# Will this change to a Trainium2 kernel pass its check?

The kernel runs 3 model parts in a row (gpt2xl, stablelm, starcoder3) on the 8 cores of one Trainium2 chip. It is written with Tile and Bass and kept as a source tree under src/, which a build step joins into one file. The check builds it, runs it in the instruction-level simulator with the race detector on, and compares the outputs with a reference. The source before the change passes.

## The change

~~~diff
--- a/src/schedule.py
+++ b/src/schedule.py
@@ -84,9 +84,10 @@
     exchanges.send_y0(m, x)
 def ahead(m, x):
     low, high = m.bank[0:4], m.bank[4:8]
-    block(m, x, 5, high, lambda s: project3.load(m, s))
+    block(m, x, 5, high)
     with section(m, "ahead") as s:
         ready = ahead2.hidden(m, s, m.bank[0:3])
+        project3.load(m, s, ready[0])
         first = ahead2.down(m, s, 0, (m.bank[3], m.bank[4]), ready)
         second = ahead2.down(m, s, 1, (m.bank[5], m.bank[6]), ready)
         first(s)
@@ -95,9 +96,9 @@
         second(s)
     enter3.gather_parts(m, x, 1)
     block(m, x, 2, low, lambda s: (enter3.selectors(m, s), down2.select(m, s, m.hid2, slice(64, 192))))
-    m.todo.add(hidden2.units(m, m.bank[5:8]))
+    block(m, x, 3, high)
+    m.todo.add(hidden2.units(m, m.bank[5:8]) + down2.units(m, (m.bank[7], m.bank[5], m.bank[6])))
 def starcoder3_enter(m, x):
-    low, high = m.bank[0:4], m.bank[4:8]
     with section(m, "rows3") as s:
         mark = enter3.sums(m, s, m.bank[4])
         m.todo.fill(s)
@@ -110,23 +111,35 @@
         m.todo.flush(s)
     project3.scatter(m, x)
     down2.scatter_a(m, x)
-    block(m, x, 3, high)
-    block(m, x, 4, low)
+    block(m, x, 4, m.bank[0:4])
+    with section(m, "finish_b") as s:
+        keys3.load(m, s, m.V3, "v_past")
+        weights(m, s, [(m.wo3, "starcoder3_w_o")])
+        m.todo.fill(s, 5)
+        finish.run(m, s, (2, 3, 4, 5), m.bank[0:4], c1.CHUNKS)
+        m.todo.fill(s, 3)
+        m.todo.flush(s)
+    exchanges.gather_rest(m, x)
+    with section(m, "own3") as s:
+        m.todo.fill(s, 3)
+        enter3.own_columns(m, s)
+        m.stream.load(s, m.bo3w, [(m.bo3w, m.ins["starcoder3_b_o"][None, :].partition_broadcast(24))])
+    down2.scatter_b(m, x, 0)
+    with section(m, "down2") as s:
+        m.todo.fill(s)
+        m.todo.flush(s)
+    down2.scatter_b(m, x, 1)
 def starcoder3_attend(m, x):
     past, new = m.bank[1:3], m.bank[3]
     with section(m, "scores3") as s:
-        turned = rotary3.key(m, s)
-        q = rotary3.query(m, s, m.bank[0])
-        keys3.load(m, s, m.V3, "v_past", q)
-        weights(m, s, [(m.wo3, "starcoder3_w_o")])
-        m.todo.fill(s)
-        views, marks = scores3.past_scores(m, s, q, past)
-        m.todo.fill(s)
-        new_mark = scores3.new_scores(m, s, rotary3.key_columns(m, s, m.bank[4], turned), new)
-        m.todo.fill(s)
-        m.todo.flush(s)
         m.act.tick(m.nc.scalar.activation(m.warm, m.minus_half, mybir.ActivationFunctionType.Exp))
         s.last(m.act, m.warm, m.minus_half)
+        turned = rotary3.key(m, s)
+        views, marks = scores3.past_scores(m, s, rotary3.query(m, s, m.bank[0]), past)
+        new_mark = scores3.new_scores(m, s, rotary3.key_columns(m, s, m.bank[4], turned), new)
+        m.sp.wait(new_mark)
+    exchanges.store_y0(m)
+    exchanges.store_rest(m)
     with section(m, "values3") as s:
         mark = scores3.minus_max(m, s, views, marks, new_mark, new, past, m.bank[0])
         warm.keep(m, s, m.bank[5], 3)
@@ -134,31 +147,16 @@
         warm.keep(m, s, m.bank[5], 2)
         values3.run(m, s, marks, m.bank[4], m.bank[0])
     values3.gather(m, x)
-    with section(m, "finish_b") as s:
-        m.todo.fill(s, 2)
-        finish.run(m, s, (2, 3, 4, 5), m.bank[0:4], c1.CHUNKS)
-        m.todo.fill(s, 3)
-    exchanges.gather_rest(m, x)
-    exchanges.store_y0(m)
 def starcoder3_leave(m, x):
-    m.todo.add(down2.units(m, (m.bank[5], m.bank[6], m.bank[7])))
-    for n in range(2):
-        with section(m, f"down2_{n}") as s:
-            if not n:
-                enter3.own_columns(m, s)
-                m.stream.load(s, m.bo3w, [(m.bo3w, m.ins["starcoder3_b_o"][None, :].partition_broadcast(24))])
-            m.todo.fill(s, 2)
-            m.todo.flush(s)
-        down2.scatter_b(m, x, n)
+    with section(m, "finish2") as s:
+        down2.finish(m, s, m.bank[0])
+        warm.keep(m, s, m.bank[5], 8)
+    down2.send(m, x)
     with section(m, "output3") as s:
         output3.run(m, s, m.bank[4])
     output3.gather(m, x)
-    with section(m, "finish2") as s:
-        down2.finish(m, s, m.bank[0])
-    down2.send(m, x)
-    exchanges.store_rest(m)
+    down2.store(m)
     output3.store(m)
-    down2.store(m)
 def phase(m, sems, outs, *stages):
     with exchange.opened(m, outs, sems) as cc:
         x = exchange.Phase(m, cc)
--- a/src/stablelm/plan.py
+++ b/src/stablelm/plan.py
@@ -17,7 +17,7 @@
     m.recvA = p("recvA", "F", 12672, [64, c.D])
     m.hid2 = p("hid2", "G", 5376, [128, c.FT, c.NB])
     m.silu = [p(f"silu{i}", "G", 6912 + 512 * i, [128, c.NB], F32) for i in range(2)]
-    m.part2 = [p(f"part2{n}", "B", 2048 * n, [128, 1024]) for n in range(2)]
+    m.part2 = [p(f"part2{n}", "D", 2048 * n, [128, 1024]) for n in range(2)]
     m.recvB = p("recvB", "E", 8192, [128, c.D])
     m.y1 = p("y1own", "C", 0, [24, c.D])
     m.st2 = p("st2", "K", 1824, [96, 5, 6], F32)
--- a/src/starcoder3/project.py
+++ b/src/starcoder3/project.py
@@ -1,8 +1,8 @@
 from src.common import gemm
 from src.starcoder3 import config as c
-def load(m, s):
+def load(m, s, *after):
     short = [m.ins["starcoder3_" + n].rearrange("(g p j) n -> p g (j n)", g=6, j=4) for n in ("w_k", "w_v")]
-    ready = m.stream.load(s, m.w3s, [(m.w3s[:, i].rearrange("p (g j) n -> p g (j n)", j=4), w) for i, w in enumerate(short)])
+    ready = m.stream.load(s, m.w3s, [(m.w3s[:, i].rearrange("p (g j) n -> p g (j n)", j=4), w) for i, w in enumerate(short)], *after)
     w_q = m.ins["starcoder3_w_q"].rearrange("(g p j) n -> p g j n", g=6, j=4)
     m.stream.load(s, m.w3, [(m.w3[:, 4 * g:4 * g + 4, 0:384], w_q[:, g]) for g in range(6)])
     copied = key_value_weights(m, s, ready)
~~~

## Review

The change moves finish_b, down2 and several loads, among them that of V3, in src/schedule.py, and places part2 in region D in src/stablelm/plan.py. What does the order in lines 80 to 159 look like?

~~~text
$ cat -n src/schedule.py | sed -n '80,159p'
80	        down2.select(m, s, m.hidA, slice(0, 64))
81	        up.run(m, s, 0, high, [(f,) for f in range(4, 7)])
82	        enter2.turn(m, s, centred, low[0])
83	    enter2.gather(m, x)
84	    exchanges.send_y0(m, x)
85	def ahead(m, x):
86	    low, high = m.bank[0:4], m.bank[4:8]
87	    block(m, x, 5, high, lambda s: project3.load(m, s))
88	    with section(m, "ahead") as s:
89	        ready = ahead2.hidden(m, s, m.bank[0:3])
90	        first = ahead2.down(m, s, 0, (m.bank[3], m.bank[4]), ready)
91	        second = ahead2.down(m, s, 1, (m.bank[5], m.bank[6]), ready)
92	        first(s)
93	    enter3.gather_parts(m, x, 0)
94	    with section(m, "ahead_b") as s:
95	        second(s)
96	    enter3.gather_parts(m, x, 1)
97	    block(m, x, 2, low, lambda s: (enter3.selectors(m, s), down2.select(m, s, m.hid2, slice(64, 192))))
98	    m.todo.add(hidden2.units(m, m.bank[5:8]))
99	def starcoder3_enter(m, x):
100	    low, high = m.bank[0:4], m.bank[4:8]
101	    with section(m, "rows3") as s:
102	        mark = enter3.sums(m, s, m.bank[4])
103	        m.todo.fill(s)
104	        mark = enter3.spread(m, s, mark, m.bank[0])
105	        m.todo.fill(s)
106	        mark = enter3.centre(m, s, mark, m.bank[0])
107	        h3 = enter3.turn(m, s, mark, m.bank[1])
108	        m.todo.fill(s)
109	        project3.run(m, s, h3, m.bank[2])
110	        m.todo.flush(s)
111	    project3.scatter(m, x)
112	    down2.scatter_a(m, x)
113	    block(m, x, 3, high)
114	    block(m, x, 4, low)
115	def starcoder3_attend(m, x):
116	    past, new = m.bank[1:3], m.bank[3]
117	    with section(m, "scores3") as s:
118	        turned = rotary3.key(m, s)
119	        q = rotary3.query(m, s, m.bank[0])
120	        keys3.load(m, s, m.V3, "v_past", q)
121	        weights(m, s, [(m.wo3, "starcoder3_w_o")])
122	        m.todo.fill(s)
123	        views, marks = scores3.past_scores(m, s, q, past)
124	        m.todo.fill(s)
125	        new_mark = scores3.new_scores(m, s, rotary3.key_columns(m, s, m.bank[4], turned), new)
126	        m.todo.fill(s)
127	        m.todo.flush(s)
128	        m.act.tick(m.nc.scalar.activation(m.warm, m.minus_half, mybir.ActivationFunctionType.Exp))
129	        s.last(m.act, m.warm, m.minus_half)
130	    with section(m, "values3") as s:
131	        mark = scores3.minus_max(m, s, views, marks, new_mark, new, past, m.bank[0])
132	        warm.keep(m, s, m.bank[5], 3)
133	        marks = scores3.exponentials(m, s, views, mark, new, past)
134	        warm.keep(m, s, m.bank[5], 2)
135	        values3.run(m, s, marks, m.bank[4], m.bank[0])
136	    values3.gather(m, x)
137	    with section(m, "finish_b") as s:
138	        m.todo.fill(s, 2)
139	        finish.run(m, s, (2, 3, 4, 5), m.bank[0:4], c1.CHUNKS)
140	        m.todo.fill(s, 3)
141	    exchanges.gather_rest(m, x)
142	    exchanges.store_y0(m)
143	def starcoder3_leave(m, x):
144	    m.todo.add(down2.units(m, (m.bank[5], m.bank[6], m.bank[7])))
145	    for n in range(2):
146	        with section(m, f"down2_{n}") as s:
147	            if not n:
148	                enter3.own_columns(m, s)
149	                m.stream.load(s, m.bo3w, [(m.bo3w, m.ins["starcoder3_b_o"][None, :].partition_broadcast(24))])
150	            m.todo.fill(s, 2)
151	            m.todo.flush(s)
152	        down2.scatter_b(m, x, n)
153	    with section(m, "output3") as s:
154	        output3.run(m, s, m.bank[4])
155	    output3.gather(m, x)
156	    with section(m, "finish2") as s:
157	        down2.finish(m, s, m.bank[0])
158	    down2.send(m, x)
159	    exchanges.store_rest(m)
~~~

Lines 80 to 159 showed the old order: block 3 and 4 after rows3, finish_b after values3, V3 loaded after the query. Which files of src/ exist, so that the files placing the tiles can be opened?

~~~text
$ wc -l src/*
    1 src/NAME
    1 src/__init__.py
  206 src/build.py
    1 src/common/__init__.py
   36 src/common/arena.py
   15 src/common/backlog.py
   41 src/common/consts.py
   32 src/common/exchange.py
   42 src/common/flip.py
   48 src/common/gemm.py
   48 src/common/lines.py
   38 src/common/norm.py
   21 src/common/stream.py
   20 src/common/tables.py
    7 src/common/warm.py
    1 src/gpt2xl/__init__.py
   29 src/gpt2xl/attention.py
   17 src/gpt2xl/config.py
   17 src/gpt2xl/down.py
   21 src/gpt2xl/exchanges.py
   20 src/gpt2xl/finish.py
   64 src/gpt2xl/front.py
   90 src/gpt2xl/head24.py
   34 src/gpt2xl/loads.py
   21 src/gpt2xl/norm1.py
   24 src/gpt2xl/norm2.py
   35 src/gpt2xl/pads.py
   61 src/gpt2xl/plan.py
   35 src/gpt2xl/project.py
   35 src/gpt2xl/qkv.py
   81 src/gpt2xl/scores.py
   34 src/gpt2xl/up.py
   35 src/gpt2xl/vectors.py
   30 src/main.py
  180 src/schedule.py
    1 src/stablelm/__init__.py
   38 src/stablelm/ahead.py
   12 src/stablelm/config.py
   55 src/stablelm/down.py
   39 src/stablelm/enter.py
   34 src/stablelm/hidden.py
   24 src/stablelm/plan.py
    1 src/starcoder3/__init__.py
   11 src/starcoder3/config.py
   30 src/starcoder3/constants.py
   72 src/starcoder3/enter.py
   17 src/starcoder3/keys.py
   16 src/starcoder3/output.py
   59 src/starcoder3/plan.py
   24 src/starcoder3/project.py
   42 src/starcoder3/rotary.py
   65 src/starcoder3/scores.py
   26 src/starcoder3/values.py
 1987 total
~~~

The file list showed starcoder3/plan.py at 59 lines. What does src/starcoder3/plan.py place, in particular in B and D?

~~~text
$ cat -n src/starcoder3/plan.py | sed -n '1,59p'
1	from src.common.arena import BF16, F32
2	from src.starcoder3 import config as c
3	def place(m):
4	    p = m.arena.place
5	    m.KT3 = p("KT3", "A", 24576, [128, c.PAIRS, c.NJ, 128])
6	    m.Kn = p("Kn", "E", 0, [128, c.PAIRS, c.NJ, 128])
7	    m.V3 = p("V3", "B", 3584, [128, c.PAIRS, c.NJ, 128])
8	    m.w3 = p("w3", "B", 0, [128, c.KT, 448])
9	    m.w3s = p("w3s", "E", 13312, [128, 2, c.KT, 32])
10	    m.b3w = p("b3w", "E", 13312, [24, 448])
11	    m.p16 = p("p16", "D", 12800, [128, c.DIN])
12	    m.p8 = p("p8", "D", 16896, [128, c.DIN // 2])
13	    m.wo3 = p("wo3", "B", 21504, [128, c.KT, 384])
14	    m.gb3 = p("gb3", "K", 1408, [128, 12, 4])
15	    m.stage3 = p("stage3", "H", 1024, [12, 512])
16	    m.pick8 = p("pick8", "K", 3808, [128, 48])
17	    enter(m, p)
18	    attention(m, p)
19	def enter(m, p):
20	    m.x3w = m.nc.dram_tensor("x3w", [c.T, c.D], BF16)[:, :]
21	    m.arena.whole[m.x3w.tensor.name] = m.x3w
22	    m.x3 = p("x3", "D", 12800, [128, 512])
23	    m.xhat3 = p("xhat3", "D", 13824, [128, 512])
24	    m.gained3 = p("gained3", "D", 14848, [128, c.KT, 24], F32)
25	    m.h3T = p("h3T", "D", 17152, [128, c.KT, 24])
26	    m.spread = [p("spread0", "G", 13952, [128, 2, 128], F32), p("spread1", "D", 18944, [128, 2, 128], F32)]
27	    m.st3 = p("st3", "K", 1952, [128, 6], F32)
28	    m.mv3 = p("mv3", "K", 2272, [128, 4], F32)
29	    m.q3 = p("q3", "B", 0, [24, 448], F32)
30	    m.q3low = p("q3low", "B", 1792, [24, 448], F32)
31	def attention(m, p):
32	    m.q72 = p("q72", "F", 16768, [72, 128], F32)
33	    m.kn = p("kn", "F", 17280, [3, 256], F32)
34	    m.vn = p("vn", "F", 18304, [3, 256], F32)
35	    m.mixall = p("mixall", "B", 41504, [128, 8, 72])
36	    m.turn = [p(f"turn{i}", "D", 13824 + 512 * i, [72, 128], F32) for i in range(2)]
37	    m.turn += [p(f"turn{i}", "D", 12800 + i * 1024, [3, 256], F32) for i in (2, 3)]
38	    m.qr = p("qr", "D", 16896, [72, 128])
39	    m.kr = p("kr", "D", 17152, [3, 256])
40	    m.vnb = p("vnb", "D", 17664, [3, 256])
41	    m.kT3 = p("kT3", "D", 18176, [128, 2, 3])
42	    m.qT3 = p("qT3", "D", 18208, [128, 72])
43	    m.mx3 = [p(f"mx3{i}", "D", 18368 + 160 * i, [128, 72]) for i in range(3)]
44	    m.P3 = p("P3", "G", 0, [128, c.NJ, c.NS])
45	    m.pnew = p("pnew", "G", 1600, [3, 72])
46	    m.mixT3 = p("mixT3", "G", 1760, [128, 72])
47	    m.rs = p("rs", "G", 1920, [128, 72], F32)
48	    m.snb = p("snb", "G", 2208, [3, 72])
49	    m.diag = p("diag", "G", 2368, [72, 72])
50	    m.neg72 = p("neg72", "G", 2528, [72, 1], F32)
51	    m.y3low = p("y3low", "H", 3712, [24, 384], F32)
52	    m.y3 = p("y3", "C", 4096, [24, 384])
53	    m.x3own = p("x3own", "C", 4864, [24, 384])
54	    m.bo3w = p("bo3w", "C", 5632, [24, 384])
55	    m.mixc = p("mixc", "C", 6400, [128, 24, 24])
56	    m.cosb = p("cosb", "K", 3040, [72, 64])
57	    m.sinb = p("sinb", "K", 3168, [72, 64])
58	    m.ss = p("ss", "K", 3296, [72, 2, 64], F32)
59	    m.mask3 = p("mask3", "K", 3904, [3, 2, 3, 12])
~~~

The file list showed gpt2xl/plan.py at 61 lines. Which gpt2xl tiles lie in regions B, D, E, F and G, so that overlaps with part2 and V3 can be seen?

~~~text
$ cat -n src/gpt2xl/plan.py | sed -n '1,61p'
1	from src.common.arena import F32
2	from src.gpt2xl import config as c
3	def place(m):
4	    p = m.arena.place
5	    m.hT = [p(f"hT{h}", "D", h * 9984, [128, c.KT, c.HALF]) for h in range(2)]
6	    tiles = ((9984, c.CUT), (15360, c.KT - c.CUT), (0, c.KT))
7	    m.h2T = [p(f"h2T{i}", "D", at, [128, 8, n, 48]) for i, (at, n) in enumerate(tiles)]
8	    m.recv = [p(f"recv{b}", "D", at, [128, c.D]) for b, at in enumerate((9984, 13184, 0, 3200, 6400, 9600))]
9	    m.wqk = [p(f"wqk{i}", "E", 3328 * i, [128, c.KT, 128]) for i in range(3)]
10	    m.wv = p("wv", "E", 9984, [128, c.KT, 192])
11	    m.w24 = p("w24", "E", 14976, [128, c.KT, 192])
12	    m.xt = [p(f"xt{b}", "A", 3200 * b, [128, c.D]) for b in range(c.BLOCKS)]
13	    m.xhat = [p(f"centred{i}", "F", 3072 + 3200 * i, [128, c.D]) for i in range(3)]
14	    m.PT = [p(f"PT{i}", "F", 7680 + 4608 * i, [128, 6, c.HALF]) for i in range(2)]
15	    m.mix = [p(f"mix{h}", "F", 16896 + 1536 * h, [128, 3, 192]) for h in range(2)]
16	    m.mixown = p("mixown", "F", 0, [96, 8, 192])
17	    m.mixT = p("mixT", "F", 4096, [128, c.KT, 96])
18	    m.xhat2 = p("xhat2", "F", 7680, [96, c.D])
19	    m.h2own = p("h2own", "F", 10880, [128, 2, c.KT, 48])
20	    m.part = [p(f"part{i}", "F", 4736 + 3200 * i, [128, c.D]) for i in range(2)]
21	    m.QT = [p(f"QT{h}", "G", 2304 * h, [128, c.SLOTS, c.HALF]) for h in range(2)]
22	    m.KTr = [p(f"KTr{h}", "G", 4608 + 2304 * h, [128, c.SLOTS, c.HALF]) for h in range(2)]
23	    m.V = p("V", "G", 9216, [128, c.BLOCKS, c.SLOTS, 65])
24	    m.hid = [p(f"hid{h}", "G", 5376 * h, [128, 6, c.HALF]) for h in range(2)]
25	    m.hid6 = [p(f"hid6{h}", "G", 5376 * h + 4608, [128, c.HALF]) for h in range(2)]
26	    m.y0 = p("y0own", "G", 10752, [96, c.D])
27	    m.xres = p("xres", "H", 0, [96, c.D], F32)
28	    m.wo = p("wo", "A", 0, [128, c.KT, c.D])
29	    m.wup = p("wup", "B", 0, [128, c.KT, c.FF])
30	    m.wdn = p("wdn", "B", 21504, [128, 6, c.D])
31	    m.wdn6 = p("wdn6", "B", 40704, [128, 400])
32	    m.wup6 = p("wup6", "F", 13408, [128, c.KT, 128])
33	    m.rowd = p("rowd", "G", 10752, [96, c.D])
34	    m.stage1 = p("stage1", "H", 0, [26, 128])
35	    m.stage1b = p("stage1b", "H", 256, [3, 128])
36	    m.stage1c = p("stage1c", "H", 512, [33, 128])
37	    m.st = [p(f"st{i}", "K", at, [128, 4, 6], F32) for i, at in enumerate((2304, 2112))]
38	    m.mv = [p(f"mv{i}", "K", at, [128, 4], F32) for i, at in enumerate((2400, 2208))]
39	    m.mx = [p(f"mx{i}", "K", at, [128, 3, 2], F32) for i, at in enumerate((1760, 1824))]
40	    m.negm = p("negm", "K", 2432, [128, c.SLOTS, c.BLOCKS])
41	    m.rinv = [p(f"rinv{i}", "K", at, [128, 3], F32) for i, at in enumerate((2496, 2240))]
42	    m.bv = p("bv", "K", 2528, [128, 192])
43	    last_head(m, p)
44	def last_head(m, p):
45	    m.xown = p("xown", "C", 0, [96, c.D])
46	    m.rowb = p("rowb", "C", 3200, [96, c.D])
47	    m.hTown = p("hTown", "C", 6400, [128, c.KT, 96])
48	    m.b24 = p("b24", "C", 8896, [96, 192])
49	    m.qkv24 = p("qkv24", "C", 9280, [96, 192])
50	    m.kT24 = p("kT24", "C", 9664, [64, 96])
51	    m.tables = [p(f"table{i}", "C", 9856 + 3072 * i, [96, 768], F32) for i in range(2)]
52	    m.bounds = [p(f"bound{i}", "C", 16000 + 32 * i, [96, 1], F32) for i in range(4)]
53	    m.masks24 = [p(f"mask24{i}", "C", 16128 + 1536 * i, [96, 768]) for i in range(2)]
54	    m.K24 = p("K24", "C", 19200, [128, 8, 96])
55	    m.V24 = p("V24", "C", 20736, [96, 8, 65])
56	    m.qT24 = p("qT24", "C", 21792, [128, 96])
57	    m.P24 = p("P24", "C", 21984, [96, 8, 96])
58	    m.negm24 = p("negm24", "C", 23520, [96, 1])
59	    m.mx24 = p("mx24", "C", 23552, [96, 2], F32)
60	    m.rinv24 = p("rinv24", "C", 23584, [96, 1], F32)
61	    m.mix24 = p("mix24", "C", 23616, [96, 64])
~~~

The file list showed common/lines.py at 48 lines. What does a section wait for on entry and what does it guarantee on exit, by fill, last, mark and tick?

~~~text
$ cat -n src/common/lines.py | sed -n '1,48p'
1	from contextlib import contextmanager
2	class Line:
3	    def __init__(self, m, name, engine, step=1):
4	        self.name, self.e, self.sem, self.step = name, engine, m.tc.alloc_semaphore("line_" + name), step
5	        self.n, self.seen, self.part = 0, {}, None
6	    def tick(self, inst):
7	        inst.then_inc(self.sem, self.step)
8	        self.n += self.step
9	        return self, self.n, self.part
10	    def wait(self, *marks):
11	        for mark in marks:
12	            if mark is None or mark[2] != self.part or self.seen.get(mark[0].name, 0) >= mark[1]:
13	                continue
14	            self.seen[mark[0].name] = mark[1]
15	            self.e.wait_ge(mark[0].sem, mark[1])
16	    def mark(self):
17	        return self, self.n, self.part
18	    def settle(self):
19	        self.wait(self.mark())
20	class Section:
21	    def __init__(self, m, serial):
22	        self.m, self.ends, self.serial = m, {}, serial
23	    def last(self, line, *tensors):
24	        for t in tensors:
25	            name = t.tensor.name
26	            self.ends.setdefault(name, [self.m.arena.whole[name], {}])[1][line.name] = (line, line.n)
27	    def fill(self, done):
28	        for t, by in self.ends.values():
29	            for line, n in by.values():
30	                done.setdefault((line.sem, n), []).append(t)
31	        for line in self.m.lines:
32	            if line.n:
33	                done.setdefault((line.sem, line.n), [])
34	@contextmanager
35	def section(m, name):
36	    done, s = {}, Section(m, m.sections)
37	    m.sections += 1
38	    for line in m.lines:
39	        line.n, line.seen, line.part = 0, {}, s.serial
40	    with m.tc.tile_critical(name=name, done=done):
41	        yield s
42	        s.fill(done)
43	def make(m):
44	    nc = m.nc
45	    m.sections = 0
46	    m.pe, m.act, m.dve, m.pool, m.sp = (
47	        Line(m, n, e) for n, e in (("pe", nc.tensor), ("act", nc.scalar), ("dve", nc.vector), ("pool", nc.gpsimd), ("sp", nc.sync)))
48	    m.lines = [m.pe, m.act, m.dve, m.pool, m.sp]
~~~

The change gave part2 new bytes at D 0 to 4096, over the recv tile of block 2 and the first 896 bytes of that of block 3, and lines.py showed that marks hold only within one section. How do fill and flush of the backlog behave?

~~~text
$ cat -n src/common/backlog.py | sed -n '1,15p'
1	from collections import deque
2	class Backlog:
3	    def __init__(self):
4	        self.units, self.late = deque(), None
5	    def add(self, units):
6	        self.units += units
7	    def fill(self, s, n=1):
8	        for _ in range(min(n, len(self.units))):
9	            follow = self.units.popleft()(s)
10	            self.flush(s)
11	            self.late = follow
12	    def flush(self, s):
13	        if self.late:
14	            self.late(s)
15	        self.late = None
~~~

The change names part2 as a stablelm tile, and the file list showed stablelm/down.py at 55 lines. Which engines write and read part2 in down2.units and scatter_b, and with which waits?

~~~text
$ cat -n src/stablelm/down.py | sed -n '1,55p'
1	from functools import partial
2	import ml_dtypes
3	import numpy as np
4	from concourse import bass, mybir
5	from src.common import flip, gemm
6	from src.common.consts import rows_of
7	from src.stablelm import config as c
8	ALU = mybir.AluOpType
9	OWN = slice(64, 96)
10	def load_selectors(m, s):
11	    table = np.zeros((8, 32, c.NA + c.NB), np.float32)
12	    for r in range(8):
13	        for a in range(16):
14	            table[r, a, 16 * r + a if r < 4 else 64 + 16 * r + a] = 1
15	            if r < 4:
16	                table[r, 16 + a, 64 + 16 * r + a] = 1
17	    t = m.nc.inline_tensor(table.astype(ml_dtypes.bfloat16), "t_selectors")
18	    m.stream.load(s, m.sel, [(m.sel[OWN, :], t[bass.ds(m.pid, 1)].rearrange("r p n -> (r p) n"))])
19	def residual(m, s, ready):
20	    m.pool.wait(ready)
21	    m.pool.tick(m.nc.gpsimd.tensor_copy(m.wd2[OWN, 5, 0:c.DIN], m.y0[OWN, :]))
22	    m.pool.tick(m.nc.gpsimd.tensor_copy(m.wd2[OWN, 5, c.DIN:c.D], m.y0[OWN, 0:c.D - c.DIN]))
23	    s.last(m.pool, m.wd2, m.y0)
24	def select(m, s, hid, cols):
25	    mark = m.pool.tick(m.nc.gpsimd.tensor_copy(hid[OWN, 5, :], m.sel[OWN, cols]))
26	    s.last(m.pool, hid, m.sel)
27	    return mark
28	def chunk(m, n, bank, s):
29	    m.todo.flush(s)
30	    a, ps = 512 * n, bank.f32[:, 0:512]
31	    pairs = [(m.hid2[0:c.drows(f), f, :], m.wd2[0:c.drows(f), f, a:a + 512]) for f in range(c.FT)]
32	    mark = gemm.chain(m, s, ps, bank, pairs, later={4: m.silu_free[0], 5: m.silu_free[1]})
33	    return lambda s: flip.copied(m, s, (m.dve, m.act)[n % 2], m.part2[n // 2][:, a % 1024:a % 1024 + 512], ps, mark, bank)
34	def units(m, banks):
35	    return [partial(chunk, m, n, banks[n % len(banks)]) for n in range(4)]
36	def scatter_a(m, x):
37	    x.scatter("R (S a) n -> S (R a) n", *((m.recvA[:, 1024 * n:1024 * n + 1024], m.partA[n]) for n in range(2)))
38	def scatter_b(m, x, n):
39	    x.scatter("R (S a) n -> S (R a) n", (m.recvB[:, 1024 * n:1024 * n + 1024], m.part2[n]))
40	def finish(m, s, bank):
41	    m.pe.wait(*bank.freed)
42	    for k, (lhsT, src) in enumerate(((m.pick8[0:64, 16:48], m.recvA), (rows_of(m, 8, 32), m.recvB))):
43	        for g in range(4):
44	            inst = m.nc.tensor.matmul(bank.f32[32 * g:32 * g + 32, :], lhsT, src[:, 512 * g:512 * g + 512], start=not k, stop=k == 1,
45	                                      tile_position=(0, 32 * g))
46	    mark = m.pe.tick(inst)
47	    s.last(m.pe, m.pick, m.pick8, m.recvA, m.recvB, bank.f32)
48	    marks = [flip.copied(m, s, (m.dve, m.act)[g % 2], m.y1[:, 512 * g:512 * g + 512], bank.f32[32 * g:32 * g + 24, :], mark, bank)
49	             for g in range(4)]
50	    bank.freed = tuple(marks)
51	def send(m, x):
52	    x.gather("R a n -> S (R a) n", (m.y1a, m.y1[0:8, :]), (m.y1b, m.y1[8:24, :]))
53	def store(m):
54	    for to, src in ((0, m.y1a), (64, m.y1b[64:128, :]), (128, m.y1b[0:64, :])):
55	        m.nc.sync.dma_start(m.outs[1][to:to + 64, :], src, cond=m.pid == 0, max_dma_last_dim=2048)
~~~

The schedule adds hidden2.units with banks 5 to 7 and now down2.units with banks 7, 5, 6 in one backlog. What does each hidden2 unit write, and how does it guard its banks?

~~~text
$ cat -n src/stablelm/hidden.py | sed -n '1,34p'
1	from functools import partial
2	from concourse import mybir
3	from src.common import gemm
4	from src.common.stream import tiled
5	from src.stablelm import config as c
6	ACT = mybir.ActivationFunctionType
7	ALU = mybir.AluOpType
8	def gate_weights(m, s):
9	    m.stream.load(s, m.wg, tiled(m.wg, m.ins["stablelm_w_gate"][:, 0:640]))
10	def up_weights(m, s):
11	    g, u = m.ins["stablelm_w_gate"], m.ins["stablelm_w_up"]
12	    m.stream.load(s, m.wu, tiled(m.wu, u[:, 0:640]))
13	    m.stream.load(s, m.wgu, tiled(m.wgu[:, :, 0:64], g[:, 640:704]) + tiled(m.wgu[:, :, 64:128], u[:, 640:704]))
14	def units(m, banks):
15	    chains = [(f, up) for f in range(c.FT) for up in (False, True)][:2 * c.FT - 1]
16	    return [partial(chain, m, f, up, banks[n % len(banks)]) for n, (f, up) in enumerate(chains)]
17	def chain(m, f, up, bank, s):
18	    w, cols = (m.wgu, slice(0, 128)) if f == 5 else (m.wu if up else m.wg, slice(128 * f, 128 * f + 128))
19	    ps, tmp, r = bank.f32[:, 0:c.NB], m.silu[f % 2], c.frows(f)
20	    mark = gemm.chain(m, s, ps, bank, [(w[:, k, cols], m.h1T[:, 4:12, 16 * k:16 * k + 16]) for k in range(c.KT)])
21	    def follow(s):
22	        if not up:
23	            m.act.wait(mark, *m.silu_free[f % 2])
24	            m.silu_ready[f % 2] = m.act.tick(m.nc.scalar.activation(tmp[0:r, :], ps[0:r, :], ACT.Silu))
25	            bank.freed = (m.silu_ready[f % 2],)
26	            s.last(m.act, bank.f32, tmp)
27	        if up or f == 5:
28	            m.dve.wait(mark, m.silu_ready[f % 2])
29	            for here, there in ((slice(0, 64), slice(64, 128)), (slice(64, 128), slice(0, 64))):
30	                inst = m.nc.vector.tensor_tensor(m.hid2[0:r, f, there], tmp[0:r, here], ps[128 - r:128, here], ALU.mult)
31	            d = m.dve.tick(inst)
32	            bank.freed, m.silu_free[f % 2] = (d,), (d,)
33	            s.last(m.dve, bank.f32, tmp, m.hid2)
34	    return follow
~~~

The change moves finish.run for blocks 2 to 5 ahead of the attention. Which tiles and banks does finish.run read and write, and on which marks does it wait?

~~~text
$ cat -n src/gpt2xl/finish.py | sed -n '1,20p'
1	from concourse import mybir
2	from src.common import gemm
3	from src.common.consts import rows_of
4	from src.gpt2xl import config as c
5	ALU = mybir.AluOpType
6	def run(m, s, blocks, banks, chunks, after=None):
7	    lo, n = 16 * c.place(blocks[0]), 16 * len(blocks)
8	    for i in range(0, len(chunks), 2):
9	        pair, use = chunks[i:i + 2], [banks[(i + g) % len(banks)] for g in range(2)]
10	        chains = [[(rows_of(m, 16 * j, n), m.recv[b][:, a:a + size]) for j, b in enumerate(blocks)] for a, size in pair]
11	        outs, read = gemm.beside(m, s, n, 512, use, chains)
12	        for g, (a, size) in enumerate(pair):
13	            m.dve.wait(read)
14	            out, x = m.y0[lo:lo + n, a:a + size], m.xres[lo:lo + n, a:a + size]
15	            mark = m.dve.tick(m.nc.vector.tensor_tensor(out, x, outs[g][:, 0:size], ALU.add))
16	            use[g].freed = (mark,)
17	            s.last(m.dve, use[g].f32, m.xres, m.y0)
18	            if after:
19	                mark = after(i + g, a, size, mark)
20	    return mark
~~~

The backlog showed that followers may cross a section. How are the stages grouped into phases at the end of src/schedule.py?

~~~text
$ cat -n src/schedule.py | sed -n '158,180p'
158	    down2.send(m, x)
159	    exchanges.store_rest(m)
160	    output3.store(m)
161	    down2.store(m)
162	def phase(m, sems, outs, *stages):
163	    with exchange.opened(m, outs, sems) as cc:
164	        x = exchange.Phase(m, cc)
165	        for stage in stages:
166	            stage(m, x)
167	        assert x.used == sems, x.used
168	def run(m):
169	    prologue(m)
170	    front.run(m)
171	    with section(m, "vectors") as s:
172	        consts.turned(m, s, m.stage1c, m.cols1, 30, 33, m.bank[6])
173	        consts.turned(m, s, m.stage2, m.cols2, 0, 32, m.bank[7])
174	        constants3.gains(m, s, m.bank[5])
175	    phase(m, 5, [m.mixown, m.K24, m.V24], gpt2xl_attention)
176	    phase(m, 3, m.h2T, gpt2xl_middle)
177	    gpt2xl_up(m)
178	    phase(m, 5, [*m.recv[0:2], m.h1T, m.y0all], gpt2xl_down)
179	    phase(m, 15, [*m.recv[2:6], m.p16, m.p8, m.q72, m.kn, m.vn, m.mixall, m.recvA, m.recvB, m.y0rest, m.y1a, m.y1b, m.y2],
180	          ahead, starcoder3_enter, starcoder3_attend, starcoder3_leave)
~~~

Read lines show 3+8 hidden2 units done by finish_b, chunk 2's copy crossing from own3 into down2, part2 over recv2 and recv3, and m.sp.wait(new_mark) followed by no tick. Open hazards: the crossing mark, D reuse, V3 over w3, and a clear unordered with the SP wait. Where is tile_critical described?

~~~text
$ grep -rnE 'tile_critical|TileCritical' docs
(library or docs, not printed)
~~~

The search pointed to docs/trainium-docs/programming-models/02-tile.md, lines 118 to 140, for the rules of the critical section. What do lines 114 to 180 of 02-tile.md say on waits, done, semaphore clearing and an engine whose wait has no tick behind it?

~~~text
$ cat -n docs/trainium-docs/programming-models/02-tile.md | sed -n '114,180p'
(library or docs, not printed)
~~~

For a section with done=, 02-tile.md line 153 says that Tile holds back each body instruction until earlier uses of its tensors are finished. Line 154 says that Tile takes tensors put on shared bytes by alloc_sbuf_tensor_at under different names as aliases, and that it orders accesses to them at the edges of a body and in the code around it. Line 157 says that a listed semaphore is counted until the context closes. The collective's rule for part2 over recv2 and recv3 stays open. Does the changed kernel pass the check?

## Verdict

1. V3 (B 3584 to 20480) now loads in finish_b without q's mark. It aliases w3, read in rows3, and wo3 aliases wdn. By 02-tile.md line 154, Tile orders accesses to tensors that alloc_sbuf_tensor_at placed on shared bytes under different names at the edges of a section with done=; q3 and q3low end at B 3584.
2. Hidden units: 3 in rows3, 5+3 in finish_b make 11, flushed there. own3 then runs chunks 0 to 2.
3. Chunk 2's copy crosses from own3 into "down2" and its mark is skipped. In a section with done=, Tile holds back a body instruction until earlier uses of its tensors are finished (02-tile.md line 153), so the wait for the bank likely comes from there; scatter_b 0 needs only chunks 0 and 1.
4. part2 (D 0 to 4096) covers recv2 and the first 896 bytes of recv3. finish.run reads those in finish_b, an earlier section; x3 at D 12800 to 13824 stays clear. Local reuse of a received out has a precedent in x3 over p16, but the collective's rule for a send source there was not read: open, likely harmless.
5. m.sp.wait(new_mark) has no tick behind it, but a listed semaphore is counted until the context closes (02-tile.md line 157), so a clear likely does not meet it.
6. Fifteen exchanges remain. The weightiest risk, step 4, likely holds.

Forecast: passes.

## The check

~~~text
tile_stack_gpt2xl_stablelm_starcoder3.py: 46 modules, 1821 lines
Relative error of output 0 in the simulator: 3.959e-03
Relative error of output 1 in the simulator: 5.808e-03
Relative error of output 2 in the simulator: 6.412e-03
1 passed
~~~

## What the pass rests on

The changed kernel passed, so the reuse left open in step 4 did not fail. V3 is now loaded in finish_b and must survive the down2 chunks, which region B for part2 would have hit. Which lines of src/starcoder3/values.py read V3, and over which pairs?

~~~text
$ cat -n src/starcoder3/values.py | sed -n '1,26p'
1	from concourse import mybir
2	from src.common import gemm
3	from src.starcoder3 import config as c
4	ALU = mybir.AluOpType
5	def run(m, s, marks, total, mix):
6	    nc = m.nc
7	    out = mix.f32
8	    m.pe.wait(*marks, *mix.freed)
9	    pairs = [(m.ones, m.P3[:, j, :]) for j in range(c.NJ)] + [(m.ones[0:3, :], m.pnew)]
10	    m.dve.wait(gemm.chain(m, s, total.f32[:, 0:72], total, pairs))
11	    rs = m.dve.tick(nc.vector.reciprocal(m.rs, total.f32[:, 0:72]))
12	    total.freed = (rs,)
13	    s.last(m.dve, total.f32)
14	    for a in range(c.PAIRS):
15	        cols = slice(12 * a, 12 * a + 12)
16	        for j in range(c.NJ):
17	            nc.tensor.matmul(out[:, cols], m.V3[:, a, j, :], m.P3[:, j, cols], start=j == 0, stop=False)
18	        g = 128 * (a // 3)
19	        inst = nc.tensor.matmul(out[:, cols], m.vnb[:, g:g + 128], m.pnew[:, cols], start=False, stop=True)
20	    m.dve.wait(m.pe.tick(inst), rs)
21	    mark = m.dve.tick(nc.vector.tensor_tensor(m.mixT3, out[:, 0:72], m.rs, ALU.mult))
22	    mix.freed = (mark,)
23	    s.last(m.pe, m.V3, m.vnb, mix.f32)
24	    s.last(m.dve, m.mixT3, m.rs, mix.f32)
25	def gather(m, x):
26	    x.gather("R p n -> S p R n", (m.mixall, m.mixT3))
~~~

The list of uses of part2 and V3 matters for the side effects of a one-line patch. Where does src/ use either tile?

~~~text
$ grep -rnE 'part2|\bV3\b' src
src/starcoder3/values.py:17:            nc.tensor.matmul(out[:, cols], m.V3[:, a, j, :], m.P3[:, j, cols], start=j == 0, stop=False)
src/starcoder3/values.py:23:    s.last(m.pe, m.V3, m.vnb, mix.f32)
src/starcoder3/plan.py:7:    m.V3 = p("V3", "B", 3584, [128, c.PAIRS, c.NJ, 128])
src/schedule.py:116:        keys3.load(m, s, m.V3, "v_past")
src/gpt2xl/front.py:5:         "V3 v3 L V4 v4 B0 l V5 v5 B1 B2").split()
src/stablelm/down.py:33:    return lambda s: flip.copied(m, s, (m.dve, m.act)[n % 2], m.part2[n // 2][:, a % 1024:a % 1024 + 512], ps, mark, bank)
src/stablelm/down.py:39:    x.scatter("R (S a) n -> S (R a) n", (m.recvB[:, 1024 * n:1024 * n + 1024], m.part2[n]))
src/stablelm/plan.py:20:    m.part2 = [p(f"part2{n}", "D", 2048 * n, [128, 1024]) for n in range(2)]
~~~

values.py line 17 reads V3 for every pair a and j, and the grep over src/ listed part2's uses: two lines of src/stablelm/down.py and its placement at plan.py line 20. With part2 back in region B, is the V3 of finish_b still intact when values3 reads it?

The choice of region D for part2 guards the early V3. V3 starts at B 3584 and is loaded in finish_b, before the down2 chunks. With part2 in region B, part2[1] lies at B 2048 to 4096, and chunk 3 writes its upper half, B 3072 to 4096. This write comes in a section after that of the V3 load, so likely nothing races, but V3's first 512 bytes per partition are lost. values3.run line 17 should then read, for a of 0 and j of 0 and 1, bytes last written through part2[1].

~~~diff
--- a/src/stablelm/plan.py
+++ b/src/stablelm/plan.py
@@ -17,7 +17,7 @@
     m.recvA = p("recvA", "F", 12672, [64, c.D])
     m.hid2 = p("hid2", "G", 5376, [128, c.FT, c.NB])
     m.silu = [p(f"silu{i}", "G", 6912 + 512 * i, [128, c.NB], F32) for i in range(2)]
-    m.part2 = [p(f"part2{n}", "D", 2048 * n, [128, 1024]) for n in range(2)]
+    m.part2 = [p(f"part2{n}", "B", 2048 * n, [128, 1024]) for n in range(2)]
     m.recvB = p("recvB", "E", 8192, [128, c.D])
     m.y1 = p("y1own", "C", 0, [24, c.D])
     m.st2 = p("st2", "K", 1824, [96, 5, 6], F32)
~~~

Bad read: the build should succeed, then the simulator should stop at src/starcoder3/values.py line 17, where PE reads V3 bytes last written through part21, likely reported as potentially conflicting. No race and no deadlock should come first.

~~~text
tile_stack_gpt2xl_stablelm_starcoder3.py: 46 modules, 1821 lines
E   concourse.bass_interp.WorkerFailure: Worker process crashed during simulation: 1 (exit code 1), 2 (exit code 1), 3 (exit code 1), 4 (exit code 1), 5 (exit code 1), 6 (exit code 1), 7 (exit code 1), 8 (exit code 1)
E   Worker 1 raised RuntimeError: Attempt to read data for sbuf tensor timed_kernel/V3_218 (id: 131) accessed memory that's potentially conflicting with
E     - timed_kernel/part21_211 (debug: Some(OpDebugInfo(OpDebugInfoData { op_name: None, tensorizer_id: None, filename: Some("tile_stack_gpt2xl_stablelm_starcoder3.py"), lineno: Some(37), bass_funcname: Some("common_arena__Arena.place"), kernel_name: Some("test_tile_stack_gpt2xl_stablelm_starcoder3:timed_kernel"), 
E    [len(self.mem_ids) = 182]
E   caused by RuntimeError: in instruction I-3600: OpDebugInfo(OpDebugInfoData { op_name: None, tensorizer_id: None, filename: Some("tile_stack_gpt2xl_stablelm_starcoder3.py"), lineno: Some(1418), bass_funcname: Some("starcoder3_values__run"), kernel_name: Some("test_tile_stack_gpt2xl_stablelm_starcoder3:timed_kernel"), 
E   (The other workers' errors are in this exception's `raised`, and on stderr.)
1 failed
~~~

## Why

The change loads V3 in section finish_b of src/schedule.py, ahead of the down2 chunks, while values3.run reads it after them. V3 starts at B 3584. In src/stablelm/plan.py, part2 moves from region B to D 0 to 4096, so the chunk copies leave V3 intact. The changed kernel passed. With that one placement put back in B, all eight workers crashed, and worker 1's message named a read of V3, in starcoder3_values__run, in potential conflict with part21. That run isolates the placement; no run isolates part2 lying over recv2 and part of recv3, or the m.sp.wait(new_mark). In these three versions, the kernel held where part2[1] was written after V3's last read or on other bytes, and failed where it was written on V3's bytes between load and read.

Read before the verdict: src/schedule.py:80-159, src/starcoder3/plan.py:1-59, src/gpt2xl/plan.py:1-61, src/common/lines.py:1-48, src/common/backlog.py:1-15, src/stablelm/down.py:1-55, src/stablelm/hidden.py:1-34, src/gpt2xl/finish.py:1-20, src/schedule.py:158-180, docs/trainium-docs/programming-models/02-tile.md:114-180.
